# Will this change to a Trainium2 kernel pass its check?

The kernel runs 3 model parts in a row (fastc, vitl, phimoe) on the 8 cores of one Trainium2 chip. It is written with Tile and Bass and kept as a source tree under src/, which a build step joins into one file. The check builds it, runs it in the instruction-level simulator with the race detector on, and compares the outputs with a reference. The source before the change passes.

## The change

~~~diff
--- a/src/common/exchange.py
+++ b/src/common/exchange.py
@@ -3,7 +3,10 @@
 class Opened:
     def __init__(self, kit, buffers, sets=1, **options):
         self.context = kit.tc.collective(replica_groups=GROUP, sems=sets, shared_outs=buffers, **options)
-        self.cc = self.context.__enter__()
+        self.cc, self.left = self.context.__enter__(), sets
+    def next(self):
+        self.left -= 1
+        return self.cc.sems[len(self.cc.sems) - self.left - 1]
     def close(self):
         self.context.__exit__(None, None, None)
 def scatter(kit, *sets, opened=None):
@@ -13,11 +16,12 @@
 def _run(kit, sets, form, opened):
     opened = opened or Opened(kit, [move[0] for moves in sets for move in moves], len(sets))
     cc = opened.cc
-    for sem, moves in zip(cc.sems, sets):
-        total = 0
+    for moves in sets:
+        sem, total = opened.next(), 0
         for dst, dst_dims, src, src_dims, *sizes in moves:
             sizes = {"R": CORES, "S": CORES} | (sizes[0] if sizes else {})
             total += cc.remote_dma_broadcast_einops(dst, src, remote_sem=sem, sizes=sizes, **{form: f"R {src_dims} -> S {dst_dims}"})
         cc.wait_inc(sem, total, acquire=[move[0] for move in moves])
-    opened.close()
+    if not opened.left:
+        opened.close()
 
--- a/src/common/flow.py
+++ b/src/common/flow.py
@@ -18,5 +18,5 @@
     def __getattr__(self, name):
         return self.now[name]
     def done(self, last, tiles):
-        return {(f.sem, f.count): list(tiles) if name == last else [] for name, f in self.now.items() if f.count}
+        return {(self.now[last].sem, self.now[last].count): list(tiles)}
 
--- a/src/common/stream.py
+++ b/src/common/stream.py
@@ -10,11 +10,11 @@
         self.kit, self.loads = kit, loads
         self.tiles, self.next, self.released, self.finished = {}, 0, 0, set()
         self.sems = [kit.tc.alloc_semaphore(f"stream{i}") for i in range(FLIGHTS)]
-        self.arrived = None
+        self.arrived = self.cap = None
     def arrival(self, tile, ap):
         self.arrived = tile, ap
     def refill(self, upto=None):
-        limit = min(len(self.loads), self.released + SLOTS, upto or len(self.loads))
+        limit = min(len(self.loads), self.released + SLOTS, upto or self.cap or len(self.loads))
         while self.next < limit:
             self._issue()
     def _issue(self):
--- a/src/phimoe/last.py
+++ b/src/phimoe/last.py
@@ -9,11 +9,14 @@
         self.kit, self.env, self.vit, self.big, self.small = kit, env, vit, big, small
         self.every = big.tile("l_every", [P, 8, KC, C.B], BF, at=0)
         self.opened = Opened(kit, [self.every[:]])
-    def send(self, h, x):
+    def send(self, h):
         kit, nc = self.kit, self.kit.nc
         mine = self.small.tile("l_mine", [P, KC, C.B], BF)
         nc.vector.tensor_copy(mine[:], h[:, :, P - C.B :])
         gather(kit, [(self.every[:], "p R k c", mine[:], "p k c")], opened=self.opened)
+        self.env.stream.arrival(self.every, self.every[0:1, 7, 0, 0:1])
+    def keep(self, x):
+        kit, nc = self.kit, self.kit.nc
         self.parts = self.big.tile("l_parts", [P, 8, KC * C.B], BF, at=4096)
         self.opened = Opened(kit, [self.parts[:]])
         self.x = self.small.tile("l_x", [P, KC * P], BF)
@@ -43,6 +46,7 @@
         nc.vector.tensor_scalar(out=part[:], in0=out[:].rearrange("p k c -> p (k c)"), scalar1=1.0 / SLOPE, scalar2=None, op0=Alu.mult)
         gather(kit, [(self.parts[:], "p R c", part[:], "p c")], opened=self.opened)
         env.stream.arrival(self.parts, self.parts[0:1, 0, 0:1])
+        env.stream.cap = None
     def total(self):
         kit, nc = self.kit, self.kit.nc
         out = kit.arena.bank("l_total", [P, KC, C.B], F32, TOTAL)
--- a/src/phimoe/layer.py
+++ b/src/phimoe/layer.py
@@ -56,8 +56,8 @@
     keys, env.y1 = env.keys, low.tile("l_y1", [P, 8, C.B], BF)
     last, norm, qkv = Last(kit, env, vit, big, small), Norm(kit, env, small), Qkv(kit, env, small)
     attn, end = Attention(kit, env, late, small), Finish(kit, env, big, small)
-    return {
-        0: [lambda: last.send(vit.h, x)],
+    return last.send, {
+        0: [lambda: last.keep(x)],
         2: [attn.clear],
         8: [last.up],
         10: [last.down],
--- a/src/vitl/attn.py
+++ b/src/vitl/attn.py
@@ -22,6 +22,7 @@
     scatter(kit, [(mine[:], "p R c", mixed[:], "p S c")])
     meanwhile()
     env.stream.arrival(mine, mine[0:1, 0, 0:1])
+    env.stream.cap = 34
     env.stream.refill()
     x = keep.tile("v_x1", [P, C.D], F32)
     for s in range(2):
--- a/src/vitl/layer.py
+++ b/src/vitl/layer.py
@@ -24,7 +24,7 @@
     keep = arena.right.restart()
     qkv(kit, env, y0, arena.left.restart(), keep, rest)
     env.stream.arrival(env.v, env.v[0:1, 0, 2:3])
-    env.stream.refill(upto=32)
+    env.stream.refill(upto=31)
     publish()
     def at_exchange():
         load_table(kit, Act.Silu)
@@ -32,8 +32,9 @@
         spread_row(kit, env.b_down[:], env.row_down, 6, "b_down")
         meanwhile()
     x = attention(kit, env, y0, arena.left.restart(), keep, at_exchange)
-    steps = beside(x)
-    start(kit, env, x, arena.left.restart())
+    send, steps = beside(x)
+    start(kit, env, x, arena.left.restart(), send)
+    env.stream.cap = 36
     full = arena.ring.tile("y1_full", [P, 8, C.D], BF, at=8 * 1024)
     mlp(kit, env, arena.left, arena.keep, steps, Publisher(kit, full))
 class Publisher:
@@ -42,10 +43,12 @@
     def meet(self, half):
         cols = slice(half * 512, (half + 1) * 512)
         self.opened = meet(self.kit, [self.full[:, :, cols]], stream=f"y1{half}")
+    def store(self, y1, half):
+        cols = slice(half * 512, (half + 1) * 512)
+        self.kit.nc.sync.dma_start(out=self.kit.outs[1][0:P, cols], in_=y1[:, cols])
     def send(self, y1, half):
         kit, nc, full, cols = self.kit, self.kit.nc, self.full, slice(half * 512, (half + 1) * 512)
         rows = kit.outs[1][:, :].rearrange("(r p) c -> p r c", p=P)
-        nc.sync.dma_start(out=rows[:, 0, cols], in_=y1[:, cols])
         store = lambda: nc.sync.dma_start(out=rows[:, 1:8, cols], in_=full[:, 1:8, cols])
         collect(kit, [(lambda r: full[:, r, cols], full[:, :, cols], y1[:, cols])], then=store, engines=(POOL, SP), opened=self.opened)
 
--- a/src/vitl/mlp.py
+++ b/src/vitl/mlp.py
@@ -1,13 +1,14 @@
 from concourse import bass
-from src.common.base import BF, F32, P, Act, Alu
+from src.common.base import BF, F32, P, SP, Act, Alu
 from src.common.norm import normed
 from src.vitl import config as C
 from src.vitl.plan import MLP_NORM as NORM, MLP_PRE as PRE, MLP_OUT as OUT
 ALL = slice(0, P)
 LAG = 2
-def start(kit, env, x, zone):
+def start(kit, env, x, zone, send):
     nc, cols = kit.nc, env.cols
     env.h = normed(kit, zone, NORM, [lambda: x[:]], [[(ALL, ALL, ALL)]], P, C.KC, lambda c: cols("g_m", c), lambda c: cols("b_m", c), C.EPS, "vm", idle=((12, 7),))
+    send(env.h)
     env.bias = zone.tile("vm_bias", [P, 32], F32)
     twice = cols.tile[:, cols.at["b_up"] : cols.at["b_up"] + 64]
     nc.gpsimd.tensor_scalar(out=env.bias[:], in0=twice[:, bass.ds(kit.pid * 4, 32)], scalar1=C.SLOPE, scalar2=None, op0=Alu.mult)
@@ -24,33 +25,34 @@
     def finish(half):
         part = slice(half * 512, (half + 1) * 512)
         nc.vector.scalar_tensor_tensor(out=y1[:, part], in0=ys[half][:], scalar=1.0 / C.SLOPE, in1=env.xb[:, part], op0=Alu.mult, op1=Alu.add)
-        publisher.send(y1, half)
-    with kit.tc.manual_schedule(engines={kit.PE}):
-        for m in range(32 + LAG):
-            if m < 32:
-                up = stream.get(f"vu{m // 4}")[:].rearrange("p (k n) -> p k n", k=8)
-                pre = arena.bank(f"vm_pre{m}", [P, P], F32, PRE[m % 3])
-                for c in range(C.KC):
-                    nc.tensor.matmul(pre[:], lhsT=up[:, c, (m % 4) * P : (m % 4 + 1) * P], rhs=env.h[:, c, :], start=c == 0, stop=c == C.KC - 1)
-                nc.scalar.activation(out=hid[:, m, :], in_=pre[:], func=Act.Silu, scale=C.SLOPE, bias=env.bias[:, m : m + 1])
-            if m == 31:
-                publisher.meet(0)
-            if m >= LAG:
-                down(m - LAG, 0)
-                if m - LAG < 8:
-                    down(m - LAG, 1)
-            for step in beside.get(m, ()) if m < 32 else ():
-                step()
-            if m % 4 == 3 and m >= 7:
-                stream.done(f"vu{(m - 4) // 4}")
-            if m >= LAG and (m - LAG) % 8 == 7:
-                stream.done(f"vl{(m - LAG) // 8 * 2}")
-            if m == 11:
-                stream.done("vr0")
-            stream.refill()
-        stream.done("vu7")
+        publisher.store(y1, half)
+    for m in range(32 + LAG):
+        if m < 32:
+            up = stream.get(f"vu{m // 4}")[:].rearrange("p (k n) -> p k n", k=8)
+            pre = arena.bank(f"vm_pre{m}", [P, P], F32, PRE[m % 3])
+            for c in range(C.KC):
+                nc.tensor.matmul(pre[:], lhsT=up[:, c, (m % 4) * P : (m % 4 + 1) * P], rhs=env.h[:, c, :], start=c == 0, stop=c == C.KC - 1)
+            nc.scalar.activation(out=hid[:, m, :], in_=pre[:], func=Act.Silu, scale=C.SLOPE, bias=env.bias[:, m : m + 1])
+        if m == 31:
+            publisher.meet(0)
+        if m >= LAG:
+            down(m - LAG, 0)
+            if m - LAG < 8:
+                down(m - LAG, 1)
+        for step in beside.get(m, ()) if m < 32 else ():
+            step()
+        if m % 4 == 3 and m >= 7:
+            stream.done(f"vu{(m - 4) // 4}")
+        if m >= LAG and (m - LAG) % 8 == 7:
+            stream.done(f"vl{(m - LAG) // 8 * 2}")
+        if m == 11:
+            stream.done("vr0")
         stream.refill()
+    stream.done("vu7")
+    stream.refill()
+    with kit.tc.manual_schedule(engines={SP}):
         finish(0)
+        publisher.send(y1, 0)
         publisher.meet(1)
         for m in range(8, 32):
             down(m, 1)
@@ -59,4 +61,5 @@
         finish(1)
         for step in beside[64]:
             step()
+        publisher.send(y1, 1)
 
--- a/src/vitl/qkv.py
+++ b/src/vitl/qkv.py
@@ -21,7 +21,8 @@
     nc, cols, stream, arena = kit.nc, env.cols, env.stream, kit.arena
     env.q, env.k, env.v = keep.tile("vq", [P, 8, P], BF), keep.tile("vk", [P, 8, P], BF), keep.tile("vv", [P, 8, SLOT], BF)
     nc.gpsimd.memset(env.v[:], 1.0)
-    opened = Opened(kit, [env.q[:], env.k[:]])
+    recv = env.v[:, :, 2 : 2 + 2 * C.E]
+    opened = Opened(kit, [env.q[:], env.k[:], recv], 3)
     h = hidden(kit, env, y0, zone)
     sends, i = {}, 0
     for n in "qk":
@@ -37,9 +38,7 @@
             else:
                 nc.scalar.activation(out=sends[n][:, m, :], in_=out[:], func=Act.Identity, bias=cols("b_" + n, m))
         stream.done(f"v{n}0", f"v{n}1")
-    scatter(kit, [(env.q[:], "p R c", sends["q"][:], "p S c"), (env.k[:], "p R c", sends["k"][:], "p S c")], opened=opened)
-    recv = env.v[:, :, 2 : 2 + 2 * C.E]
-    opened = Opened(kit, [recv])
+        scatter(kit, [((env.q if n == "q" else env.k)[:], "p R c", sends[n][:], "p S c")], opened=opened)
     between()
     send = zone.tile("s_v", [P, 8, P], BF)
     for s in range(2):
~~~

## Review

In src/common/flow.py, done returned one entry for each flow with a nonzero count, with the tiles on the one named by last; the change keeps that one alone. This look asks where the flows and done are used and who consumes the returned map.

~~~text
$ grep -rnE 'Flows|\.done\(|flow\.|Opened|opened|scatter\(|gather\(|import.*exchange' src
src/vitl/layer.py:44:        self.opened = meet(self.kit, [self.full[:, :, cols]], stream=f"y1{half}")
src/vitl/layer.py:50:        collect(kit, [(lambda r: full[:, r, cols], full[:, :, cols], y1[:, cols])], then=store, engines=(POOL, SP), opened=self.opened)
src/vitl/mlp.py:45:                stream.done(f"vu{(m - 4) // 4}")
src/vitl/mlp.py:47:                stream.done(f"vl{(m - LAG) // 8 * 2}")
src/vitl/mlp.py:49:                stream.done("vr0")
src/vitl/mlp.py:51:        stream.done("vu7")
src/vitl/attn.py:22:    scatter(kit, [(mine[:], "p R c", mixed[:], "p S c")])
src/vitl/attn.py:32:    env.stream.done("vo0", "vo1")
src/vitl/qkv.py:2:from src.common.exchange import Opened, scatter
src/vitl/qkv.py:24:    opened = Opened(kit, [env.q[:], env.k[:]])
src/vitl/qkv.py:39:        stream.done(f"v{n}0", f"v{n}1")
src/vitl/qkv.py:40:    scatter(kit, [(env.q[:], "p R c", sends["q"][:], "p S c"), (env.k[:], "p R c", sends["k"][:], "p S c")], opened=opened)
src/vitl/qkv.py:42:    opened = Opened(kit, [recv])
src/vitl/qkv.py:51:    stream.done("vv0", "vv1")
src/vitl/qkv.py:52:    scatter(kit, [(recv, "p R c", send[:], "p S c")], opened=opened)
src/common/rank0.py:4:from src.common.exchange import Opened
src/common/rank0.py:9:    return Opened(kit, wholes, sets, alternate_barrier_sems=True, stream=stream)
src/common/rank0.py:10:def collect(kit, *sets, then=None, engines=(POOL,), stream=None, opened=None):
src/common/rank0.py:11:    opened = opened or meet(kit, [whole for moves in sets for _, whole, _ in moves], len(sets), stream)
src/common/rank0.py:12:    cc = opened.cc
src/common/rank0.py:29:    opened.close()
src/common/flow.py:12:class Flows:
src/common/exchange.py:3:class Opened:
src/common/exchange.py:9:def scatter(kit, *sets, opened=None):
src/common/exchange.py:10:    _run(kit, sets, "rearrange", opened)
src/common/exchange.py:11:def gather(kit, *sets, opened=None):
src/common/exchange.py:12:    _run(kit, sets, "repeat", opened)
src/common/exchange.py:13:def _run(kit, sets, form, opened):
src/common/exchange.py:14:    opened = opened or Opened(kit, [move[0] for moves in sets for move in moves], len(sets))
src/common/exchange.py:15:    cc = opened.cc
src/common/exchange.py:22:    opened.close()
src/common/attend.py:2:from src.common.flow import Flows
src/common/attend.py:12:        kit.attend_flows = Flows(kit, "at", ("fill", "red", "neg", "turn", "took", "home", "stack", "exp", "pv", "inv", "mix"))
src/common/attend.py:133:        done.update(kit.attend_flows.done("home" if heads == 1 else "took", [*used, *s.tiles, kit.ones, kit.ident, *([kit.first] if heads == 2 else [])]))
src/phimoe/layer.py:51:    env.stream.done("kpast")
src/phimoe/last.py:2:from src.common.exchange import Opened, gather
src/phimoe/last.py:11:        self.opened = Opened(kit, [self.every[:]])
src/phimoe/last.py:16:        gather(kit, [(self.every[:], "p R k c", mine[:], "p k c")], opened=self.opened)
src/phimoe/last.py:18:        self.opened = Opened(kit, [self.parts[:]])
src/phimoe/last.py:44:        gather(kit, [(self.parts[:], "p R c", part[:], "p c")], opened=self.opened)
(59 lines in all)
~~~

The listing, cut at part of its 59 lines, showed Flows in src/common/attend.py at lines 12 and 133, with last set to home or took. This read asks who waits on those flows.

~~~text
$ cat -n src/common/attend.py | sed -n '1,80p'
1	from src.common.base import BF, F32, P, Act, Alu
2	from src.common.flow import Flows
3	E = 64
4	RING = 3
5	class Shape:
6	    def __init__(self, **fields):
7	        self.__dict__.update(fields)
8	def attend(kit, s, zone, mixed, bias):
9	    tc, nc, arena, n = kit.tc, kit.nc, kit.arena, s.name
10	    heads, tiles = len(s.heads), s.q_tiles
11	    if not hasattr(kit, "attend_flows"):
12	        kit.attend_flows = Flows(kit, "at", ("fill", "red", "neg", "turn", "took", "home", "stack", "exp", "pv", "inv", "mix"))
13	    ring = 3 if heads == 2 else 2
14	    rows, stack = (arena.banks(f"{n}_{kind}", [P, 512], F32, range(at, at + size)) for kind, at, size in (("rows", 0, ring), ("stack", 3, RING)))
15	    out, turned = arena.bank(n + "_out", [P, 512], F32, 6), arena.bank(n + "_turn", [P, 512], F32, 7)
16	    back = turned if heads == 2 else arena.bank(n + "_back", [P, 512], F32, 2)
17	    fills, stacks = sum(map(len, s.fills)), sum(map(len, s.stacks))
18	    top = [zone.tile(f"{n}_top{i}", [P, fills], F32) for i in range(3)]
19	    negm = [zone.tile(f"{n}_negm{i}", [P, heads], BF) for i in range(3)]
20	    shift = [zone.tile(f"{n}_shift{i}", [P, P], BF) for i in range(2)] if heads == 2 else []
21	    prob = [zone.tile(f"{n}_prob{i}", [P, heads * s.k_tiles, P], BF) for i in range(3)]
22	    inv = [zone.tile(f"{n}_inv{i}", [P, heads], F32) for i in range(2)]
23	    mix = [zone.tile(f"{n}_mix{i}", [P, heads * E], BF) for i in range(2)]
24	    used = [*rows, *stack, out, turned, *([back] if heads == 1 else []), *top, *negm, *shift, *prob, *inv, *mix]
25	    done = {}
26	    with tc.tile_critical(name=n, done=done):
27	        f = kit.attend_flows.start()
28	        shifted, turns = {}, {"n": 0}
29	        def warm(n, bank):
30	            for _ in range(n):
31	                nc.tensor.matmul(bank, lhsT=kit.ones[:, 0:P], rhs=kit.ones[:, 0 : bank.shape[1]], start=True, stop=True)
32	        def fill(j, g):
33	            at = fills * j + sum(map(len, s.fills[:g]))
34	            for k, (h, lo, hi) in enumerate(s.fills[g]):
35	                f.red.wait(nc.tensor, at + k - ring + 1)
36	                dst = rows[(at + k) % ring][:, 0 : hi - lo]
37	                f.fill.up(nc.tensor.matmul(dst, lhsT=s.raw(h, j), rhs=s.keys(h)[:, lo:hi], start=True, stop=True))
38	        def turn(j, what):
39	            if heads == 1 and what == "back":
40	                f.home.wait(nc.tensor, j)
41	            else:
42	                f.took.wait(nc.tensor, turns["n"])
43	                turns["n"] += 1
44	            if what == "neg":
45	                f.neg.wait(nc.tensor, j + 1)
46	                shifted[j] = turns["n"]
47	                if heads == 1:
48	                    inst = nc.tensor.matmul(turned[E : E + 1, 0:P], lhsT=negm[j % 3][:], rhs=kit.ident[:], start=True, stop=True)
49	                else:
50	                    for h, base in enumerate(s.heads):
51	                        inst = nc.tensor.matmul(turned[base : base + E, 0:P], lhsT=negm[j % 3][:, h : h + 1].to_broadcast([P, E]), rhs=kit.ident[:], start=True, stop=True)
52	            else:
53	                f.mix.wait(nc.tensor, j + 1)
54	                inst = nc.tensor.matmul(back[0 : heads * E, 0:P], lhsT=mix[j % 2][:], rhs=kit.ident[:], start=True, stop=True)
55	            f.turn.up(inst)
56	        def put(j, g):
57	            at = stacks * j + sum(map(len, s.stacks[:g]))
58	            f.took.wait(nc.tensor, shifted[j])
59	            group = s.stacks[g]
60	            for k in range(len(group)):
61	                f.exp.wait(nc.tensor, at + k - RING + 1)
62	            banks = [stack[(at + k) % RING] for k in range(len(group))]
63	            if heads == 2:
64	                for (h, keys), bank in zip(group, banks):
65	                    base, width = s.heads[h], len(keys)
66	                    rhs = shift[j % 2][base : base + E, :].unsqueeze(1).to_broadcast([E, width, P])
67	                    nc.tensor.matmul(bank[:, 0 : width * P], lhsT=kit.first[base : base + E, :], rhs=rhs, start=True, stop=False)
68	            for i in range(max(len(keys) for _, keys in group)):
69	                for (h, keys), bank in zip(group, banks):
70	                    if i < len(keys):
71	                        last = i == len(keys) - 1
72	                        inst = nc.tensor.matmul(bank[:, i * P : (i + 1) * P], lhsT=s.k(h, keys[i]), rhs=s.q(h, j), start=heads == 1, stop=heads == 1 or last)
73	                        if last:
74	                            f.stack.up(inst)
75	        def pv(j):
76	            f.exp.wait(nc.tensor, stacks * (j + 1))
77	            f.mix.wait(nc.tensor, j)
78	            for h in range(heads):
79	                for i in range(s.k_tiles):
80	                    inst = nc.tensor.matmul(out[:, h * (E + 1) : (h + 1) * (E + 1)], lhsT=prob[j % 3][:, h * s.k_tiles + i, :], rhs=s.value(h, i), start=i == 0, stop=i == s.k_tiles - 1)
~~~

This read asks how the second half of the file closes its critical section and which flow comes last.

~~~text
$ cat -n src/common/attend.py | sed -n '80,133p'
80	                    inst = nc.tensor.matmul(out[:, h * (E + 1) : (h + 1) * (E + 1)], lhsT=prob[j % 3][:, h * s.k_tiles + i, :], rhs=s.value(h, i), start=i == 0, stop=i == s.k_tiles - 1)
81	            f.pv.up(inst)
82	        warm(s.warm, stack[0][:])
83	        lag = {"fill": 0, "neg": 1, "put": 1, "pv": 3, "back": 4}
84	        steps = [(what, t - lag[what] + ((what, g) in s.early), g) for t in range(-1, tiles + 4) for what, g in s.order]
85	        steps = [step for step in steps if 0 <= step[1] < tiles]
86	        idle = {("fill", 0): 5, ("fill", 1): 4, ("fill", 2): 3}
87	        for what, j, g in steps:
88	            if what == "neg" and ("fill", j) in idle:
89	                warm(idle["fill", j], out[:])
90	            if j == tiles - 1 and what in ("pv", "back"):
91	                f.red.wait(nc.tensor, fills * tiles)
92	                warm(4 if what == "pv" else 1, rows[0][:])
93	            {"fill": lambda: fill(j, g), "neg": lambda: turn(j, "neg"), "put": lambda: put(j, g), "pv": lambda: pv(j), "back": lambda: turn(j, "back")}[what]()
94	        order = [spec for group in s.fills for spec in group]
95	        for j in range(tiles + 3):
96	            if j < tiles:
97	                for k, (h, lo, hi) in enumerate(order):
98	                    at = fills * j + k
99	                    f.fill.wait(nc.vector, at + 1)
100	                    f.red.up(nc.vector.tensor_reduce(out=top[j % 3][:, k : k + 1], in_=rows[at % ring][:, 0 : hi - lo], axis=kit.X, op=Alu.max))
101	                nc.vector.wait_ge(f.red.sem, fills * (j + 1))
102	                view = top[j % 3][:].rearrange("p (a h) -> p h a", h=heads)
103	                f.neg.up(nc.vector.tensor_reduce(out=negm[j % 3][:], in_=view, axis=kit.X, op=Alu.max, negate=True))
104	            if 0 <= j - 3 < tiles:
105	                i = j - 3
106	                f.pv.wait(nc.vector, i + 1)
107	                nc.vector.reciprocal(inv[i % 2][:], s.sums(out)).then_inc(f.inv.sem, 1)
108	                f.inv.count += 1
109	                nc.vector.wait_ge(f.inv.sem, i + 1)
110	                view = mix[i % 2][:].rearrange("p (h e) -> p h e", h=heads)
111	                f.mix.up(nc.vector.tensor_tensor(out=view, in0=s.values(out), in1=inv[i % 2][:].unsqueeze(2).to_broadcast([P, heads, E]), op=Alu.mult))
112	        nc.scalar.activation(out=negm[2][0:1, 0:1], in_=kit.ones[0:1, 0:1], func=Act.Exp)
113	        turns = 0
114	        for what, j, g in steps:
115	            if what in ("neg", "back"):
116	                turns += 1
117	                f.turn.wait(nc.scalar, turns)
118	                if what == "back":
119	                    (f.home if heads == 1 else f.took).up(nc.scalar.activation(out=mixed(j), in_=back[0 : heads * E, 0:P], func=Act.Identity, bias=bias))
120	                elif heads == 1:
121	                    f.took.up(nc.scalar.copy(out=s.row(j), in_=turned[E : E + 1, 0:P]))
122	                else:
123	                    f.took.up(nc.scalar.copy(out=shift[j % 2][:], in_=turned[:, 0:P]))
124	            if what == "put":
125	                at = stacks * j + sum(map(len, s.stacks[:g]))
126	                f.pv.wait(nc.scalar, j - 2)
127	                for k, (h, keys) in enumerate(s.stacks[g]):
128	                    f.stack.wait(nc.scalar, at + k + 1)
129	                    w = len(keys)
130	                    first = h * s.k_tiles + keys[0]
131	                    src = stack[(at + k) % RING][:, 0 : w * P].rearrange("p (i q) -> p i q", i=w)
132	                    f.exp.up(nc.scalar.activation(out=prob[j % 3][:, first : first + w, :], in_=src, func=Act.Exp, scale=s.scale))
133	        done.update(kit.attend_flows.done("home" if heads == 1 else "took", [*used, *s.tiles, kit.ones, kit.ident, *([kit.first] if heads == 2 else [])]))
~~~

Lines 26, 27 and 133 of src/common/attend.py show each attend call restarting its eleven flows inside tile_critical with done as the map. This look asks what the docs say about tile_critical and done maps.

~~~text
$ grep -rnE 'tile_critical|manual_schedule|done=' docs
(library or docs, not printed)
~~~

The page docs/trainium-docs/programming-models/02-tile.md, lines 118 to 176, covers the done map of a critical section. This read asks what happens to semaphores that a body increments but the map leaves out.

~~~text
$ cat -n docs/trainium-docs/programming-models/02-tile.md | sed -n '118,197p'
(library or docs, not printed)
~~~

Lines 147 and 157 of 02-tile.md say that, for a section with done=, a listed semaphore is counted across sections while the context is open, and that the body's wait_ge values are raised by its count on entry; line 173 leaves unlisted ones to the kernel. This look asks how often attend is entered and with which shapes.

~~~text
$ grep -rnE 'attend\(|attend_flows|Shape\(|TileContext|heads=|sem_clear|tile_critical' src
src/vitl/attn.py:13:    shape = Shape(
src/vitl/attn.py:14:        name="va", heads=[0, C.E], q_tiles=8, k_tiles=8, scale=0.125, order=ORDER, early=[], warm=0,
src/vitl/attn.py:20:    attend(kit, shape, zone, lambda j: mixed[:, j, :], env.bv[:])
src/common/stream.py:26:        with kit.tc.tile_critical(name=f"load{self.next}", done=done):
src/common/attend.py:8:def attend(kit, s, zone, mixed, bias):
src/common/attend.py:11:    if not hasattr(kit, "attend_flows"):
src/common/attend.py:12:        kit.attend_flows = Flows(kit, "at", ("fill", "red", "neg", "turn", "took", "home", "stack", "exp", "pv", "inv", "mix"))
src/common/attend.py:26:    with tc.tile_critical(name=n, done=done):
src/common/attend.py:27:        f = kit.attend_flows.start()
src/common/attend.py:133:        done.update(kit.attend_flows.done("home" if heads == 1 else "took", [*used, *s.tiles, kit.ones, kit.ident, *([kit.first] if heads == 2 else [])]))
src/common/group.py:8:        with self.kit.tc.tile_critical(name=f"{self.name}_{self.count}", done=done):
src/fastc/attn.py:22:    shape = Shape(
src/fastc/attn.py:23:        name="fa", heads=[0], q_tiles=10, k_tiles=10, scale=0.125, order=ORDER, early=[("fill", 0)], warm=8,
src/fastc/attn.py:29:    attend(kit, shape, zone, lambda j: mixed[:, SHIFT + j * P : SHIFT + (j + 1) * P], env.bv[:])
~~~

The grep showed attend entered at src/fastc/attn.py line 29 with one head and src/vitl/attn.py line 20 with two. This read asks for the fills and stacks of the fastc one, which give the counts that its flows leave behind.

~~~text
$ cat -n src/fastc/attn.py | sed -n '1,53p'
1	from concourse import bass
2	from src.common.attend import Shape, attend
3	from src.common.base import BF, F32, P, Alu
4	from src.common.exchange import Opened, scatter
5	from src.common.late import Late
6	from src.common.project import down
7	from src.common.warm import warm
8	from src.fastc import config as C
9	from src.fastc.plan import ATTN_OUT as OUT
10	SHIFT = 4
11	ORDER = [("fill", 1), ("neg", 0), ("pv", 0), ("fill", 2), ("put", 0), ("put", 1), ("fill", 0), ("back", 0), ("put", 2)]
12	def meet_mixed(kit, env, keep):
13	    env.mixed = keep.tile("mixed", [C.E, C.T + 2 * SHIFT], BF)
14	    env.window = keep.tile("window", [P, 4, C.WIN], BF)
15	    opened = Opened(kit, [env.window[:]])
16	    kit.nc.gpsimd.memset(env.mixed[:, 0:SHIFT], 0.0)
17	    kit.nc.gpsimd.memset(env.mixed[:, SHIFT + C.T :], 0.0)
18	    return opened
19	def attention(kit, env, tiles, zone, keep, meanwhile, opened):
20	    nc, q, k, v, mixed = kit.nc, env.q, env.k, env.v, env.mixed
21	    ka = env.ka[:].rearrange("p t r i -> p t (r i)")
22	    shape = Shape(
23	        name="fa", heads=[0], q_tiles=10, k_tiles=10, scale=0.125, order=ORDER, early=[("fill", 0)], warm=8,
24	        fills=[[(0, 0, 512)], [(0, 512, 1024)], [(0, 1024, 1280)]], stacks=[[(0, range(0, 4))], [(0, range(4, 8))], [(0, range(8, 10))]],
25	        q=lambda h, j: q[:, j * P : (j + 1) * P], raw=lambda h, j: q[:, j * P : (j + 1) * P], keys=lambda h: k[:].rearrange("p r c -> p (r c)"),
26	        k=lambda h, i: k[:, i, 0:P] if i < 8 else ka[:, i - 8, :], value=lambda h, i: v[:, i, :], row=lambda j: q[C.E : C.E + 1, j * P : (j + 1) * P],
27	        values=lambda out: out[:, 0 : C.E].unsqueeze(1), sums=lambda out: out[:, C.E : C.E + 1], tiles=[q, k, env.ka, v, mixed, env.bv],
28	    )
29	    attend(kit, shape, zone, lambda j: mixed[:, SHIFT + j * P : SHIFT + (j + 1) * P], env.bv[:])
30	    window = env.window
31	    def windows(first, step, width):
32	        m = mixed[:, first : first + width]
33	        return bass.AP(m.tensor, m.offset, [list(m.ap[0]), [step, 8], [1, width]])
34	    moves = []
35	    for lo, hi, first, step in ((0, C.AL, 256, 128), (C.AL, C.BL, -4, 32), (C.BL, C.WIN, 252, 128)):
36	        moves.append((window[:, :, lo:hi], "(R p) s c", windows(SHIFT + first, step, hi - lo), "(s p) S c", {"p": 16}))
37	    scatter(kit, moves, opened=opened)
38	    warm(kit, 2, 4, "fo")
39	    meanwhile()
40	    env.stream.arrival(window, window[0:1, 0, 0:1])
41	    env.stream.refill()
42	    warm(kit, 4, 4, "fo2")
43	    wo = env.stream.get("o")[:, 0:2048].rearrange("p (s n) -> p s n", s=4)
44	    y0, y1 = (kit.arena.bank(f"fo_y{t}", [n, C.D], F32, OUT[t]) for t, n in enumerate((P, C.N1)))
45	    groups = [([y0[:]], C.ALL), ([y1[:]], slice(P, C.WIN))]
46	    down(kit, groups, lambda c, part: window[:, c, part], lambda c: wo[:, c, :], 4, env.rows["o"][:])
47	    env.stream.done("o")
48	    env.stream.refill()
49	    def new_x(t, y):
50	        new = keep.tile(f"fo_x{t}", y.shape, F32)
51	        nc.vector.tensor_tensor(out=new[:], in0=y[:], in1=tiles[t]()[:], op=Alu.add)
52	        return new
53	    return [Late(y.shape[0], lambda t=t, y=y: new_x(t, y)) for t, y in enumerate((y0, y1))]
~~~

fa has 3 fills by 10 tiles, so fill and red end at 30, while va starts its waits at 1. This read asks which engine finishes the v projection in src/vitl/qkv.py, since va starts behind it.

~~~text
$ cat -n src/vitl/qkv.py | sed -n '16,52p'
16	    h = zone.tile("v_h", [P, C.KC, P], BF)
17	    for c in range(C.KC):
18	        affine(kit, nc.scalar if c < C.HALF else nc.vector, h[:, c, :], turned[:, c % C.HALF, :], cols("g_a", c), cols("b_a", c))
19	    return h
20	def qkv(kit, env, y0, zone, keep, between):
21	    nc, cols, stream, arena = kit.nc, env.cols, env.stream, kit.arena
22	    env.q, env.k, env.v = keep.tile("vq", [P, 8, P], BF), keep.tile("vk", [P, 8, P], BF), keep.tile("vv", [P, 8, SLOT], BF)
23	    nc.gpsimd.memset(env.v[:], 1.0)
24	    opened = Opened(kit, [env.q[:], env.k[:]])
25	    h = hidden(kit, env, y0, zone)
26	    sends, i = {}, 0
27	    for n in "qk":
28	        sends[n] = zone.tile("s_" + n, [P, 8, P], BF)
29	        for m in range(8):
30	            w = stream.get(f"v{n}{m // 4}")[:].rearrange("p (k n) -> p k n", k=8)
31	            out = arena.bank(f"{n}ps{m}", [P, P], F32, QK[i % 4])
32	            i += 1
33	            for c in range(C.KC):
34	                nc.tensor.matmul(out[:], lhsT=w[:, c, (m % 4) * P : (m % 4 + 1) * P], rhs=h[:, c, :], start=c == 0, stop=c == C.KC - 1)
35	            if m % 2:
36	                nc.vector.tensor_scalar(out=sends[n][:, m, :], in0=out[:], scalar1=cols("b_" + n, m), scalar2=None, op0=Alu.add)
37	            else:
38	                nc.scalar.activation(out=sends[n][:, m, :], in_=out[:], func=Act.Identity, bias=cols("b_" + n, m))
39	        stream.done(f"v{n}0", f"v{n}1")
40	    scatter(kit, [(env.q[:], "p R c", sends["q"][:], "p S c"), (env.k[:], "p R c", sends["k"][:], "p S c")], opened=opened)
41	    recv = env.v[:, :, 2 : 2 + 2 * C.E]
42	    opened = Opened(kit, [recv])
43	    between()
44	    send = zone.tile("s_v", [P, 8, P], BF)
45	    for s in range(2):
46	        w = stream.get(f"vv{s}")[:].rearrange("p (k n) -> p k n", k=8)
47	        out = arena.bank(f"vps{s}", [P, 512], F32, V[s])
48	        for c in range(C.KC):
49	            nc.tensor.matmul(out[:], lhsT=h[:, c, :], rhs=w[:, c, :], start=c == 0, stop=c == C.KC - 1)
50	        nc.scalar.copy(out=send[:, 4 * s : 4 * s + 4, :], in_=out[:].rearrange("p (a b) -> p a b", b=P))
51	    stream.done("vv0", "vv1")
52	    scatter(kit, [(recv, "p R c", send[:], "p S c")], opened=opened)
~~~

Line 50 shows nc.scalar.copy finishing v while lines 44 to 50 name no DVE instruction. This look asks where the interpreter raises for reads of unwritten or reassigned SBUF and PSUM bytes, to weigh a bad read against a data race.

~~~text
$ grep -rnE '(now|belongs|written by|overwritten).{0,30}another tensor|another tensor|[Uu]nwritten|uninitialized|not been written|never been written' lib/concourse
(library or docs, not printed)
~~~

The stub grep pointed to bass_interp_rust.pyi line 462: with check_uninitialized_reads at its default of True, a read of unwritten bytes or of those of another tensor raises. The stale-count hazard is the heaviest so far: va_rows0 lies in bank 0. This look asks which PSUM banks the plan file gives to the qkv stages that come before, so that the last user of bank 0 is known.

~~~text
$ grep -rnE '^(QK|V|PRE|TURN|[A-Z_]+) *=|^[A-Z_, ]+ = ' src/vitl/plan.py
1:QKV_NORM, QKV_QK, QKV_V = 0, (1, 2, 3, 4), (5, 6)
2:ATTN_OUT = (0, 1)
3:MLP_NORM, MLP_PRE, MLP_OUT = (2, 3), (4, 5, 6), (0, 1)
~~~

Bank 0 is QKV_NORM in plan line 1. This read asks what hidden puts first in its zone and bank 0.

~~~text
$ cat -n src/vitl/qkv.py | sed -n '1,19p'
1	from src.common.base import BF, F32, P, Act, Alu
2	from src.common.exchange import Opened, scatter
3	from src.common.norm import affine, normalize
4	from src.common.warm import warm
5	from src.vitl import config as C
6	from src.vitl.plan import QKV_NORM as NORM, QKV_QK as QK, QKV_V as V
7	SLOT = 2 * C.E + 4
8	def hidden(kit, env, y0, zone):
9	    nc, cols = kit.nc, env.cols
10	    z = zone.tile("v_z", [P, 512], BF)
11	    normalize(kit, zone, y0[:], z[:], C.EPS, "vn")
12	    warm(kit, 8, 5, "vn")
13	    turned = kit.arena.bank("v_zt", [P, C.HALF, P], F32, NORM)
14	    for c in range(C.HALF):
15	        nc.tensor.matmul(turned[:, c, :], lhsT=z[:, c * P : (c + 1) * P], rhs=kit.ident[:], start=True, stop=True)
16	    h = zone.tile("v_h", [P, C.KC, P], BF)
17	    for c in range(C.KC):
18	        affine(kit, nc.scalar if c < C.HALF else nc.vector, h[:, c, :], turned[:, c % C.HALF, :], cols("g_a", c), cols("b_a", c))
19	    return h
~~~

This read asks how src/common/arena.py places zone tiles after restart and whether each bank call makes a new tensor on the same bank.

~~~text
$ cat -n src/common/arena.py | sed -n '1,36p'
1	KB = 1024
2	SLOTS, SLOT_BYTES = 14, 8 * KB
3	PLAN = (("const", 12 * KB), ("rows", 11 * KB), ("ring", SLOTS * SLOT_BYTES), ("keep", 14 * KB), ("left", 19 * KB), ("right", 23 * KB))
4	BANK = 2 * KB
5	SIZE = {"dt.bfloat16": 2, "dt.float32": 4}
6	class Zone:
7	    def __init__(self, pool, name, start, size):
8	        self.pool, self.name, self.start, self.size, self.used, self.most = pool, name, start, size, 0, 0
9	    def tile(self, name, shape, dtype, at=None):
10	        width = SIZE[str(dtype)]
11	        for n in shape[1:]:
12	            width *= n
13	        at = self.used if at is None else at
14	        end = at + (width + 31) // 32 * 32
15	        assert end <= self.size, f"zone {self.name}: {name} ends at {end} of {self.size}"
16	        self.used = max(self.used, end)
17	        self.most = max(self.most, self.used)
18	        return self.pool.tile(list(shape), dtype, name=name, offset=self.start + at)
19	    def restart(self, at=0):
20	        self.used = at
21	        return self
22	    def part(self, start, size):
23	        assert start + size <= self.size
24	        return Zone(self.pool, f"{self.name}+{start}", self.start + start, size)
25	class Arena:
26	    def __init__(self, sbuf, psum):
27	        self.psum, self.zones, at = psum, {}, 0
28	        for name, size in PLAN:
29	            self.zones[name] = Zone(sbuf, name, at, size)
30	            at += size
31	    def __getattr__(self, name):
32	        return self.zones[name]
33	    def bank(self, name, shape, dtype, bank):
34	        return self.psum.tile(list(shape), dtype, name=name, offset=bank * BANK)
35	    def banks(self, name, shape, dtype, numbers):
36	        return [self.bank(f"{name}{i}", shape, dtype, n) for i, n in enumerate(numbers)]
~~~

The last lines gave arena offsets: va_top0 to va_negm and va_shift start a restarted left zone whose first 1024 bytes were v_z, and each bank call makes a new tensor.

## Verdict

1. The change to src/common/flow.py lists a single flow in done: home for fa, took for va. Before, line 21 listed each nonzero flow.
2. Both sections share eleven semaphores (src/common/attend.py lines 11, 12, 27). 02-tile.md lines 147 and 157 give rebasing of the body's waits to listed semaphores; line 173 leaves unlisted ones to the kernel. No sem_clear appeared in the grep of src/.
3. fa has 3 fills by 10 tiles, so fill and red stand at 30 when va begins. DVE's first wait in va, fill at 1 (line 99), passes at once.
4. DVE then reads va_rows0 in bank 0 before PE's fill. Bank 0 held v_zt (plan line 1, qkv.py line 13). va_top0 lies on the old v_z bytes, whose PE reads come early, so nothing likely holds DVE, while PE still has v's matmuls (qkv.py lines 45 to 49) and awaits q and k. The stub says that, by default, a read of another tensor's bytes raises.
5. Should PE come first, a race would show instead. A semaphore race weighs less: each flow's increments come from one engine.
6. Open: the three-set Opened across between(), Publisher's store and send order on SP, Last.send and Last.keep, the narrowed manual schedule. Their waits were not read and weigh less.

Forecast: bad read.

## The check

~~~text
tile_stack_fastc_vitl_phimoe.py: 41 modules, 1590 lines
E   concourse.bass_interp.WorkerFailure: Worker process crashed during simulation: 1 (exit code 1), 2 (exit code 1), 3 (exit code 1), 4 (exit code 1), 5 (exit code 1), 6 (exit code 1), 7 (exit code 1), 8 (exit code 1)
E   Worker 1 raised RuntimeError: Attempt to read data for psum tensor va_turn_2755 (id: 118) accessed memory that's potentially conflicting with
E     - warm_dw1_1859 (debug: Some(OpDebugInfo(OpDebugInfoData { op_name: None, tensorizer_id: None, filename: Some("tile_stack_fastc_vitl_phimoe.py"), lineno: Some(58), bass_funcname: Some("common_arena__Arena.bank"), kernel_name: Some("test_tile_stack_fastc_vitl_phimoe:timed_kernel"), 
E     - f2_y1_2111 (debug: Some(OpDebugInfo(OpDebugInfoData { op_name: None, tensorizer_id: None, filename: Some("tile_stack_fastc_vitl_phimoe.py"), lineno: Some(58), bass_funcname: Some("common_arena__Arena.bank"), kernel_name: Some("test_tile_stack_fastc_vitl_phimoe:timed_kernel"), 
E    [len(self.mem_ids) = 186]
E   caused by RuntimeError: in instruction I-3339: OpDebugInfo(OpDebugInfoData { op_name: None, tensorizer_id: None, filename: Some("tile_stack_fastc_vitl_phimoe.py"), lineno: Some(501), bass_funcname: Some("common_attend__attend"), kernel_name: Some("test_tile_stack_fastc_vitl_phimoe:timed_kernel"), 
E   (The other workers' errors are in this exception's `raised`, and on stderr.)
1 failed
~~~

## Finding the cause

The run answered bad read: a read of va_turn found bytes of warm_dw1 and f2_y1, in an instruction traced in attend. The patch brings back the full map in Flows.done; the question is whether the check passes with the rest of the change kept.

The message names va_turn, PSUM bank 7 in src/common/attend.py line 15, read in attend while its bytes were last written through warm_dw1 and f2_y1. In fa each of 10 tiles takes one neg and one back turn, so lines 38 to 55 leave turn at 10 + 10 = 20. The change to done in src/common/flow.py lists one flow, home in fa and took in va, so Tile no longer counts turn across sections and adds no entry count to the waits for turn in va. ACT's first wait there, turn at 1 on line 117, is met by fa's increments, and the copy on line 123 likely reads turned before PE's matmul on line 51 has written it. The other unlisted flows lose their entry counts in the same way.

~~~diff
--- a/src/common/flow.py
+++ b/src/common/flow.py
@@ -18,5 +18,5 @@
     def __getattr__(self, name):
         return self.now[name]
     def done(self, last, tiles):
-        return {(self.now[last].sem, self.now[last].count): list(tiles)}
+        return {(f.sem, f.count): list(tiles) if name == last else [] for name, f in self.now.items() if f.count}
 
~~~

With every flow that has a nonzero count listed again, the waits in va count from fa's totals and the read of va_turn follows PE's write. The check likely passes, though the Publisher, Last and collective parts of the change were not fully read.

~~~text
tile_stack_fastc_vitl_phimoe.py: 41 modules, 1590 lines
Relative error of output 0 in the simulator: 3.739e-03
Relative error of output 1 in the simulator: 4.566e-03
Relative error of output 2 in the simulator: 6.089e-03
1 passed
~~~

## Why

The change cut Flows.done in src/common/flow.py to one flow: home for section fa, took for va. Both sections draw on one set of eleven semaphores in src/common/attend.py. According to 02-tile.md, for a section with done=, Tile keeps a running count of each listed semaphore while the context is open and raises the body's wait_ge values on it by the count reached at entry. Turn was left out, and fa raises it to 20, so ACT's wait for 1 in va likely held nothing back. The run reported a read of va_turn over bytes of warm_dw1 and f2_y1. Restoring the full map alone made the check pass, which bears out the cause but does not isolate which omitted flow mattered.

In these runs, the check passed with every flow of nonzero count listed in done for fa and va, and failed with one flow listed per section.

Read before the verdict: src/common/attend.py:1-80, src/common/attend.py:80-133, docs/trainium-docs/programming-models/02-tile.md:118-197, src/fastc/attn.py:1-53, src/vitl/qkv.py:16-52, src/vitl/qkv.py:1-19, src/common/arena.py:1-36.
